# Will this change to a Trainium2 kernel pass its check?

The kernel runs 3 model parts in a row (bertl, mixerl, mpt1b) on the 8 cores of one Trainium2 chip. It is written with Tile and Bass and kept as a source tree under src/, which a build step joins into one file. The check builds it, runs it in the instruction-level simulator with the race detector on, and compares the outputs with a reference. The source before the change passes.

## The change

~~~diff
--- a/src/bertl/attention.py
+++ b/src/bertl/attention.py
@@ -89,29 +89,28 @@
     yield softmax.divide(k, sums[1], mix[:, :, 1, :], 6)
     softmax.send(k, 0)
     yield Done("mix0_sent")
-    yield Done("mix0", 3.5, 1.8)
+    yield Done("mix0", 2.0, 1.2)
 def owners(k):
     r = oproj.Rows(k, 0)
     yield qkv.augment(k, "q", 1, 128, 640)
-    for t in (1, 2, 3):
-        yield scores.one_tile(k, 1, scores.negated(k, 2), t)
-        if t == 1:
-            k.stream.catch_up(18, k.last_max, k.stream.EARLY)
-        yield k.warmer.step(3)
-        if t < 3:
-            yield k["rows"].spread(t - 1)
+    yield scores.one_tile(k, 1, scores.negated(k, 2), 1)
+    k.stream.catch_up(14, k.last_max, k.stream.EARLY)
+    yield k.warmer.step(3)
+    yield scores.one_tile(k, 1, scores.negated(k, 2), 2)
+    yield k["rows"].spread(0)
     k["columns_b"].flip()
     yield Step(pe=0.1, v=0.3, slack=0.3)
     yield Done("columns_b")
     yield Need("mix0")
     yield r.turn()
     yield Idle("v")
-    yield scores.one_tile(k, 1, scores.negated(k, 2), 4)
     for h in range(2):
+        yield scores.one_tile(k, 1, scores.negated(k, 2), 3 + h)
         yield from r.half(h)
     yield r.normalize()
     for h in range(2):
         yield scores.row(k, 2, (1, 5), h, "s", k.banks.misc)
+    yield k["rows"].spread(1)
     yield softmax.two_blocks(k, 0)
     yield softmax.two_blocks(k, 2)
     yield Idle("v")
--- a/src/bertl/ffn.py
+++ b/src/bertl/ffn.py
@@ -31,7 +31,7 @@
                 yield Done("part1_h2")
             if (n, h) == (1, 0):
                 put_off_down(k)
-                k.stream.catch_up(8, k.last_gelu, k.stream.EARLY)
+                k.stream.catch_up(12, k.last_gelu, k.stream.EARLY)
         yield Done(f"part{n}_up")
         for t in range(a, z):
             yield from down(k, "first", t, "vs")
@@ -50,7 +50,8 @@
     for t in range(4):
         if t == 2:
             yield Done("rest_half")
-            yield Need("delta_sent")
+        if t >= 2:
+            yield Need(("delta_sent", "h2_crit_sent")[t - 2])
         yield from down(k, "rest", t, "ss", 4)
     yield Need("m_crit_landed")
     yield send(k, "rest", 1, 2, 4, k["m_crit_landed"])
--- a/src/bertl/norm_m.py
+++ b/src/bertl/norm_m.py
@@ -23,7 +23,7 @@
     k.stream.catch_up(8, total.last, k.stream.EARLY)
     yield finish(k, "first", total, 96)
 def rest(k):
-    yield Need("m_crit_sent")
+    yield Need("m_rest_sent")
     total = None
     for t in range(4):
         if t % 2 == 0:
--- a/src/mixerl/channel_norm.py
+++ b/src/mixerl/channel_norm.py
@@ -11,14 +11,14 @@
     k["delta_in"].land()
     nc, x2, n = k.nc, k.keep("x2", k.buf("x2")), k.buf("nc")
     k.keep("x2_begun", nc.vector.tensor_tensor(out=x2, in0=k["y0_first"], in1=k["deltaR"].rearrange("p r c -> p (r c)"), op=ALU.add))
-    k.beside_channel_norm(k["x2_begun"])
+    k.warmer.emit(4, rhs=k["deltaR"].rearrange("p r c -> p (r c)")[:, :512])
     norm.normalize(k, n, x2, *norm.stats(k, x2, ROWS, EPS))
     yield Step(v=4.5)
     for i in range(2):
         dst = k.keep(f"h2_crit{i}", k.buf(f"h2_crit{i}"))
         k.keep(f"h2_crit{i}_in", rows_to_all(k, dst, n[i * OWN : (i + 1) * OWN, :]))
         yield Done(f"h2_crit{i}", 2.5, 1.2)
-    k.warmer.emit(8, rhs=n[:, :512])
+    yield Done("h2_crit_sent")
     ps, mine = flip(k, n, ROWS), k.keep("h2T_rest", k.buf("h2T_rest"))
     nc.vector.tensor_copy(out=mine, in_=ps[:, :, CRIT:])
     yield Step(pe=0.5, v=0.6)
@@ -26,6 +26,7 @@
     every = k.keep("h2_rest", k.buf("h2_rest"))
     arrival = to_all(k, every.rearrange("p r j t -> p r (j t)"), k["h2T_rest"].rearrange("p j t -> p (j t)"), after=after)
     k.keep("h2_rest_in", arrival)
+    k.behind_h2_rest()
 def residual(k):
     yield Need("h2_crit1")
     yield Idle("v")
--- a/src/schedule.py
+++ b/src/schedule.py
@@ -26,7 +26,7 @@
     first = lambda n, row, step, after=None: sent.append(
         Outgoing(k, k.buf(f"y0_all_first{n}"), k["y0_first"][32 * n : 32 * n + 32, :], y0, ((2, row, step),), after)
     )
-    k.beside_channel_norm = lambda begun: first(0, 1, 2, begun)
+    k.behind_h2_rest = lambda: first(0, 1, 2)
     yield Need("n3_sent")
     first(1, 0, 2)
     sent.append(Outgoing(k, k.buf("y1_all_crit"), k["y1_crit"], y1, ((2, 1, 2),)))
~~~

## Review

The diff moves the sending of y0_all_first0 behind h2_rest, moves score tiles in owners, replaces one Need name, adds a Need and a Done for h2_crit_sent, and changes the numbers of Done mix0. Which steps does src/schedule.py run, and where are beside_channel_norm and the sends placed?

~~~text
$ cat -n src/schedule.py | sed -n '1,80p'
1	from concourse import mybir
2	from src.bertl import attention, ffn as bffn, loads as bloads, norm_m, oproj, qkv
3	from src.common.outputs import Outgoing
4	from src.common.warm import Warmer
5	from src.common.weave import Alone, Done, Idle, Need, Weaver
6	from src.mixerl import channel_ffn, channel_norm, fold, loads as mloads, token_mix, token_norm
7	from src.mpt1b import fold as pfold, loads as ploads, mlp, norm as pnorm
8	ENGINES = {mybir.EngineType.PE, mybir.EngineType.Activation, mybir.EngineType.DVE, mybir.EngineType.SP}
9	def spine(k):
10	    yield from norm_m.first(k)
11	    yield from token_norm.lane(k)
12	    yield from token_mix.lane(k)
13	    yield from channel_norm.lane(k)
14	def tail(k):
15	    yield from channel_ffn.finish(k, "crit")
16	    yield from pnorm.lane(k)
17	def side_work(k):
18	    yield Need("columns_b")
19	    yield Need("mix1_sent")
20	    yield Idle("v")
21	    yield mloads.prepare(k)
22	    yield Idle("v")
23	    yield fold.fold(k)
24	def outputs(k):
25	    y0, y1, sent = k.outs[0], k.outs[1], []
26	    first = lambda n, row, step, after=None: sent.append(
27	        Outgoing(k, k.buf(f"y0_all_first{n}"), k["y0_first"][32 * n : 32 * n + 32, :], y0, ((2, row, step),), after)
28	    )
29	    k.beside_channel_norm = lambda begun: first(0, 1, 2, begun)
30	    yield Need("n3_sent")
31	    first(1, 0, 2)
32	    sent.append(Outgoing(k, k.buf("y1_all_crit"), k["y1_crit"], y1, ((2, 1, 2),)))
33	    first(2, 512, 1)
34	    yield Done("y0_out", 0, 8.7)
35	    yield Need("n3T")
36	    for x in sent:
37	        x.store()
38	    yield Need("m_rest_sent")
39	    yield Need("y0_rest")
40	    rest = Outgoing(k, k.buf("y0_all_rest"), k["y0_rest"], y0, ((4, 768, 1),))
41	    yield Done("y0_rest_out", 0, 5.7)
42	    yield Need("y1_rest")
43	    last = Outgoing(k, k.buf("y1_all_rest"), k["y1_rest"][32:, :], y1, ((2, 0, 2), (2, 512, 1)))
44	    yield Done("y1_out", 3.0, 5.7)
45	    rest.store()
46	    yield Need("p1")
47	    last.store()
48	    yield Need("y2_sent")
49	    for x in k["y2_sent"]:
50	        x.store()
51	def run(k):
52	    with k.tc.manual_schedule(engines=ENGINES):
53	        bloads.load_early(k)
54	        k.warmer = Warmer(k)
55	        qkv.make_room(k)
56	        k.warmer.emit(11)
57	        bloads.load_late(k)
58	        mloads.load_up(k)
59	        ploads.load_up(k)
60	        mloads.load_rest(k)
61	        Weaver(k.warmer).run([
62	            spine(k), tail(k), norm_m.rest(k), channel_ffn.finish(k, "rest"), outputs(k),
63	            Alone(attention.lane(k)), channel_ffn.crit(k), channel_norm.residual(k), mlp.turn(k), side_work(k), pfold.lane(k),
64	            oproj.rest(k), bffn.lane_first(k), bffn.send_half(k), bffn.lane_rest(k), channel_ffn.rest(k), mlp.lane(k),
65	        ])
~~~

The diff keeps the wait for delta_sent before rest tile 2 in src/bertl/ffn.py and adds one for h2_crit_sent before tile 3. In which order does the feed-forward lane send its parts?

~~~text
$ cat -n src/bertl/ffn.py | sed -n '1,75p'
1	from src.bertl.config import FIRST, HIDDEN_TILES, K_STEPS, PARTS, REST, SENDS, WIDTHS
2	from src.common.exchange import to_owners
3	from src.common.ffn import down_unit, up_unit
4	from src.common.tokens import OWN
5	from src.common.weave import Done, Need
6	from src.mpt1b.loads import put_off_down
7	def up_part(k, n, h, hid, at, each=8):
8	    x, w = k[f"x1_all{n}"], WIDTHS[n] // OWN
9	    out = hid[:, h, at : at + w, :].rearrange("p i (r q) -> p r i q", q=OWN)
10	    rhs = lambda j: x[:, :, j, :]
11	    return up_unit(k, k["w_up"], h, w * 128, rhs, K_STEPS, out, "p (r i q) -> p r i q", dict(r=8, q=OWN), k["b_up"], each)
12	def down(k, which, t, who, each=8):
13	    hid, part = k[f"hid_{which}"], k[f"part_{which}"]
14	    return down_unit(k, k["w_down"], lambda j: hid[:, j, t, :], HIDDEN_TILES, 0, part[:, t, :], who, each)
15	def send(k, which, n, a, z, after=None):
16	    rcv = k.keep(f"rcv_{which}{n}", k.buf(f"rcv_{which}{n}"))
17	    k.keep(f"rs_{which}{n}", to_owners(k, rcv, k[f"part_{which}"][:, a:z, :], "R (S q) i c -> S (R q) i c", after, q=OWN))
18	    return Done(f"b_{which}{n}", 2.6 if which == "first" else 5.0, 1.45 * (z - a))
19	def lane_first(k):
20	    sends = {z - 1: (n, a, z) for n, (a, z) in enumerate(SENDS)}
21	    for n in FIRST:
22	        _, a, z = PARTS[n]
23	        yield Need(f"x1_{n}")
24	        k[f"x1_in{n}"].land()
25	        if n == 0:
26	            for b in ("hid", "part"):
27	                k.keep(f"{b}_first", k.buf(f"{b}_first"))
28	        for h in range(HIDDEN_TILES):
29	            yield from up_part(k, n, h, k["hid_first"], a)
30	            if (n, h) == (1, 2):
31	                yield Done("part1_h2")
32	            if (n, h) == (1, 0):
33	                put_off_down(k)
34	                k.stream.catch_up(8, k.last_gelu, k.stream.EARLY)
35	        yield Done(f"part{n}_up")
36	        for t in range(a, z):
37	            yield from down(k, "first", t, "vs")
38	            if t in sends:
39	                yield send(k, "first", *sends[t])
40	    yield Done("first_done")
41	def lane_rest(k):
42	    for n in REST:
43	        yield Need(f"x1_{n}")
44	        k[f"x1_in{n}"].land()
45	        if n == REST[0]:
46	            for b in ("hid", "part"):
47	                k.keep(f"{b}_rest", k.buf(f"{b}_rest"))
48	        for h in range(HIDDEN_TILES):
49	            yield from up_part(k, n, h, k["hid_rest"], PARTS[n][1], 4)
50	    for t in range(4):
51	        if t == 2:
52	            yield Done("rest_half")
53	            yield Need("delta_sent")
54	        yield from down(k, "rest", t, "ss", 4)
55	    yield Need("m_crit_landed")
56	    yield send(k, "rest", 1, 2, 4, k["m_crit_landed"])
57	    yield Done("b_rest_sent")
58	def send_half(k):
59	    yield Need("rest_half")
60	    yield Need("tok_begun")
61	    yield send(k, "rest", 0, 0, 2, k["tok_begun"])
~~~

The diff changes the Need in norm_m.rest from m_crit_sent to m_rest_sent and the catch_up number in attention and ffn. What does norm_m read after that Need?

~~~text
$ cat -n src/bertl/norm_m.py | sed -n '1,60p'
1	from src.bertl.config import EPS, SENDS
2	from src.common import norm
3	from src.common.reduce import OwnerSum
4	from src.common.weave import Done, Idle, Need, Step
5	def finish(k, which, total, rows):
6	    n2, y0 = k.buf(f"n2_{which}"), k.keep(f"y0_{which}", k.buf(f"y0_{which}"))
7	    v = total.value()
8	    mean, rstd = norm.stats(k, v, rows, EPS)
9	    if which == "rest":
10	        k.stream.catch_up(4, k.last_stats)
11	    norm.affine(k, y0, v, mean, rstd, k["row_gm"][:rows, :], k["row_bm"][:rows, :], n2[:rows, :])
12	    return Step(v=4.2)
13	def first(k):
14	    yield Need("x1c2")
15	    yield Need("first_done")
16	    total = OwnerSum(k, 96, 7)
17	    yield total.add_flipped(k["x1c"])
18	    for n, (a, z) in enumerate(SENDS):
19	        yield Need(f"b_first{n}")
20	        k[f"rs_first{n}"].land()
21	        for t in range(a, z):
22	            yield total.add_tile(t, k[f"rcv_first{n}"][:, t - a, :])
23	    k.stream.catch_up(8, total.last, k.stream.EARLY)
24	    yield finish(k, "first", total, 96)
25	def rest(k):
26	    yield Need("m_crit_sent")
27	    total = None
28	    for t in range(4):
29	        if t % 2 == 0:
30	            yield Need(f"b_rest{t // 2}")
31	            k[f"rs_rest{t // 2}"].land()
32	        if total is None:
33	            total = OwnerSum(k, 64, 5)
34	            yield total.add_flipped(k["x1r"])
35	        yield total.add_tile(t, k[f"rcv_rest{t // 2}"][:, t % 2, :])
36	    yield Need("n3_sent")
37	    yield Idle("v")
38	    yield finish(k, "rest", total, 64)
39	    yield Done("y0_rest")
~~~

src/schedule.py runs channel_ffn.crit and channel_ffn.rest beside norm_m.rest. Which sends and Needs stand there around m_rest_sent?

~~~text
$ cat -n src/mixerl/channel_ffn.py | sed -n '1,75p'
1	from concourse import mybir
2	from src.common.exchange import to_owners
3	from src.common.ffn import down_unit, up_unit
4	from src.common.flip import flip
5	from src.common.reduce import OwnerSum
6	from src.common.weave import Done, Need, Only, Step
7	from src.mixerl import channel_norm
8	from src.mixerl.config import CRIT, HIDDEN_TILES, K_STEPS, ROWS
9	TILES = {"crit": (0, 2), "rest": (2, 6)}
10	def crit(k):
11	    hid, part, turned = (k.keep(f"{b}_crit", k.buf(f"{b}_crit")) for b in ("hid2", "part2", "h2T"))
12	    yield Need("h2_crit0")
13	    yield Only(True)
14	    yield from turn(k, 0, turned)
15	    channel_norm.send_rest(k, k.last_turned)
16	    yield Done("h2_rest_sent")
17	    yield Done("h2_rest", 3.0, 6.5)
18	    for i in range(2):
19	        for h in range(HIDDEN_TILES):
20	            rhs, out = lambda j: turned[:, i, j, :], hid[:, h, i : i + 1, :]
21	            yield from up_unit(k, k["w_cup"], h, 128, rhs, K_STEPS, out, "p (i t) -> p i t", dict(i=1), k["b_fold"])
22	        if i == 0:
23	            yield from turn(k, 1, turned)
24	        yield from down(k, "crit", i, "vs", 8)
25	        yield send(k, "crit", i, i + 1, 2.3)
26	    yield Only(False)
27	    yield Done("m_crit_sent")
28	def turn(k, i, turned):
29	    yield Need(f"h2_crit{i}")
30	    k[f"h2_crit{i}_in"].land()
31	    k.last_turned = k.nc.vector.tensor_copy(out=turned[:, i, :, :], in_=flip(k, k[f"h2_crit{i}"][:, 0, :], 128))
32	    k.warmer.emit(3 * (i == 0))
33	    yield Step(pe=0.55, v=0.75)
34	def rest(k):
35	    yield Need("h2_rest")
36	    k["h2_rest_in"].land()
37	    hid, every = k.keep("hid2_rest", k.buf("hid2_rest")), k["h2_rest"]
38	    k.keep("part2_rest", k.buf("part2_rest"))
39	    for h in range(HIDDEN_TILES):
40	        rhs, out = lambda j: every[:, :, j, :], hid[:, h, :, :].rearrange("p i (r q) -> p r i q", q=16)
41	        yield from up_unit(k, k["w_cup"], h, 512, rhs, K_STEPS, out, "p (r i q) -> p r i q", dict(r=8, q=16), k["b_fold"], 4)
42	    for t in range(4):
43	        yield from down(k, "rest", t, "ss", 4)
44	    yield send(k, "rest", 0, 4, 3.0)
45	    yield Done("m_rest_sent")
46	def down(k, which, t, who, each):
47	    hid, part = k[f"hid2_{which}"], k[f"part2_{which}"]
48	    return down_unit(k, k["w_cdown"], lambda j: hid[:, j, t, :], HIDDEN_TILES, 0, part[:, t, :], who, each)
49	def send(k, which, a, z, lag):
50	    rcv = k.keep(f"rcv2_{which}{a}", k.buf(f"rcv2_{which}{a}"))
51	    k.keep(f"rs2_{which}{a}", to_owners(k, rcv, k[f"part2_{which}"][:, a:z, :], "R (S q) i c -> S (R q) i c", q=16))
52	    return Done(f"m_{which}{z - 1}", lag, 1.5 * (z - a))
53	def finish(k, which):
54	    a, z = TILES[which]
55	    lo, hi = (0, CRIT) if which == "crit" else (CRIT, ROWS)
56	    yield Need("x2")
57	    yield Need(f"m_{which}{0 if which == 'crit' else z - a - 1}")
58	    total = OwnerSum(k, hi, z - a)
59	    for t in range(z - a):
60	        if which == "crit":
61	            yield Need(f"m_{which}{t}")
62	            k[f"rs2_crit{t}"].land()
63	        elif t == 0:
64	            k["rs2_rest0"].land()
65	        yield total.add_tile(lo // 16 + t, k[f"rcv2_crit{t}"][:, 0, :] if which == "crit" else k["rcv2_rest0"][:, t, :])
66	    if which == "crit":
67	        k.keep("m_crit_landed", total.last)
68	        yield Done("m_crit_landed")
69	    y1 = k.keep(f"y1_{which}", k.buf(f"y1_{which}"))
70	    k.nc.vector.tensor_tensor(out=y1, in0=total.value(), in1=k["x2"][:hi, :], op=mybir.AluOpType.add)
71	    yield Step(v=1.3)
72	    yield Done(f"y1_{which}")
~~~

The diff changes the catch_up numbers and moves a spread on the keep named rows in src/bertl/attention.py. Where are catch_up and spread defined, and which code reads the rows that spread fills?

~~~text
$ grep -rnE 'spread|"rows"|row_[a-z]+|catch_up|last_max|last_gelu|class Columns|class Rows|last_stats' src
src/bertl/norm_m.py:10:        k.stream.catch_up(4, k.last_stats)
src/bertl/norm_m.py:11:    norm.affine(k, y0, v, mean, rstd, k["row_gm"][:rows, :], k["row_bm"][:rows, :], n2[:rows, :])
src/bertl/norm_m.py:23:    k.stream.catch_up(8, total.last, k.stream.EARLY)
src/bertl/plan.py:59:    "row_gm": Buf((96, 1024), A, "p.up"),
src/bertl/plan.py:60:    "row_bm": Buf((96, 1024), A, "p.up"),
src/bertl/attention.py:99:            k.stream.catch_up(18, k.last_max, k.stream.EARLY)
src/bertl/attention.py:102:            yield k["rows"].spread(t - 1)
src/bertl/ffn.py:34:                k.stream.catch_up(8, k.last_gelu, k.stream.EARLY)
src/bertl/scores.py:13:    k.last_max = k.nc.vector.tensor_reduce(out=out, in_=scores, axis=axis, op=ALU.max, negate=True)
src/bertl/loads.py:19:    vectors = {"row_gm": w["bertl_g_m"], "row_bm": w["bertl_b_m"], "row_gt": w["mixerl_g_t0"], "row_bt": w["mixerl_b_t0"]}
src/bertl/loads.py:20:    k.keep("rows", RowVectors(k, {**vectors, "row_bcd": w["mixerl_b_c0down"]}, nc.gpsimd))
src/bertl/oproj.py:12:class Rows:
src/common/norm.py:11:        self.k.last_stats = self.k.nc.vector.bn_stats(out=self.st[: self.rows, self.n, :], in_=x)
src/common/stream.py:33:    def catch_up(self, n, after, used=LATE):
src/common/rows.py:8:    def spread(self, i):
src/common/columns.py:3:class Columns:
src/common/ffn.py:12:    k.last_gelu = k.nc.scalar.activation(out=out, in_=src, func=ACT.Gelu_apprx_tanh, bias=0.0 if bias is None else bias[:, h : h + 1], scale=1.0)
src/mixerl/plan.py:9:    "row_gt": Buf((96, 1024), "norm", T),
src/mixerl/plan.py:10:    "row_bt": Buf((96, 1024), "norm", T),
src/mixerl/plan.py:11:    "row_bcd": Buf((96, 1024), "norm", Y),
src/mixerl/channel_norm.py:33:    k.nc.vector.tensor_tensor(out=x2, in0=x2, in1=k["row_bcd"][:ROWS, :], op=ALU.add)
src/mixerl/token_norm.py:8:        yield k["rows"].spread(i)
src/mixerl/token_norm.py:11:    norm.affine(k, h, y0, mean, rstd, k["row_gt"][:ROWS, :], k["row_bt"][:ROWS, :], tmp)
src/mixerl/token_norm.py:15:    yield k["rows"].spread(4)
~~~

The grep showed catch_up defined at src/common/stream.py line 33. What does its count mean, and which loads does it release or tie to the given instruction?

~~~text
$ cat -n src/common/stream.py | sed -n '1,80p'
1	from itertools import groupby
2	from src.common.order import wait_for
3	class Load:
4	    def __init__(self, out, in_, tile=None):
5	        self.out, self.in_, self.tile = out, in_, out if tile is None else tile
6	def issue(k, loads, engine=None):
7	    for x in loads:
8	        (engine or k.nc.sync).dma_start(out=x.out, in_=x.in_)
9	class Stream:
10	    EARLY, LATE = 6, 3
11	    def __init__(self, k):
12	        self.k, self.queue, self.n, self.used = k, [], 0, self.EARLY
13	        self.ring = [k.tc.alloc_semaphore(f"stream{x}") for x in range(self.EARLY)]
14	    def add(self, loads, after=None):
15	        for tile, group in groupby(loads, key=lambda x: id(x.tile)):
16	            self.section(list(group), after)
17	    def section(self, loads, after):
18	        k, tile, turns = self.k, loads[0].tile, {}
19	        done = {}
20	        with k.tc.tile_critical(name=f"load{self.n}", done=done) as section:
21	            for x in loads:
22	                landed = self.ring[self.n % self.used]
23	                self.n += 1
24	                if landed in turns:
25	                    k.nc.sync.wait_ge(landed, 16 * turns[landed])
26	                turns[landed] = turns.get(landed, 0) + 1
27	                k.nc.sync.dma_start(out=x.out, in_=x.in_).then_inc(landed, 16)
28	            done.update({(sem, 16 * n): [tile] for sem, n in turns.items()})
29	        if after is not None:
30	            wait_for(k, section, after, "the links have room then")
31	    def put_off(self, loads):
32	        self.queue += loads
33	    def catch_up(self, n, after, used=LATE):
34	        self.used = used
35	        self.add(self.queue[:n], after)
36	        del self.queue[:n]
37	def by_partition(k, name, weight):
38	    t = k.keep(name, k.buf(name))
39	    return [Load(t, weight.rearrange("(p j) n -> p j n", p=128))]
40	def by_rows(k, name, weight, parts=1, slot=0):
41	    t = k.keep(name, k.buf(name, slot))
42	    view = weight.rearrange("(j p) n -> p j n", p=128)
43	    n = view.shape[1]
44	    step = n // parts
45	    return [Load(t[:, a : a + step, :], view[:, a : a + step, :], t) for a in range(0, n, step)]
~~~

Line 35 of src/common/stream.py takes the first n queued loads in order, so moving four of them later matters. Which loads are put off, in which order, and on which tiles?

~~~text
$ grep -rnE 'put_off|by_rows|by_partition|stream\.|Load\(' src
src/mpt1b/loads.py:7:        loads += [Load(t[:, j, a : a + run], view[:, x * steps + j, a : a + run], t) for j in range(steps) for a in range(0, n, run)]
src/mpt1b/loads.py:11:    k.stream.add(loads[:12])
src/mpt1b/loads.py:12:    k.stream.put_off(loads[12:])
src/mpt1b/loads.py:13:def put_off_down(k):
src/mpt1b/loads.py:14:    k.stream.put_off(pieces(k, "w_pdown", "mpt1b_w_down"))
src/bertl/norm_m.py:10:        k.stream.catch_up(4, k.last_stats)
src/bertl/norm_m.py:23:    k.stream.catch_up(8, total.last, k.stream.EARLY)
src/bertl/inputs.py:10:    return [Load(k["x"][t], tile_rows(k.ins["bertl_x"], t)) for t in range(5)]
src/bertl/inputs.py:13:    issue(k, [Load(k["x1"][:, a:z, :], view[:, a:z, :]) for a, z in ((0, 2), (2, 5))])
src/bertl/attention.py:99:            k.stream.catch_up(18, k.last_max, k.stream.EARLY)
src/bertl/ffn.py:6:from src.mpt1b.loads import put_off_down
src/bertl/ffn.py:33:                put_off_down(k)
src/bertl/ffn.py:34:                k.stream.catch_up(8, k.last_gelu, k.stream.EARLY)
src/bertl/loads.py:5:from src.common.stream import Load, by_partition, by_rows, issue
src/bertl/loads.py:10:    wq, wk, wv = (by_partition(k, f"w_{n}", w[f"bertl_w_{n}"]) for n in "qkv")
src/bertl/loads.py:21:    issue(k, by_rows(k, "w_o", w["bertl_w_o"], 2))
src/bertl/loads.py:22:    issue(k, by_rows(k, "w_up", w["bertl_w_up"]) + by_rows(k, "w_down", w["bertl_w_down"]))
src/bertl/loads.py:27:        own = [Load(t[i * OWN : (i + 1) * OWN, :], own_rows(k.ins["bertl_x"], tile, pid)) for i, tile in enumerate(range(*tiles))]
src/bertl/loads.py:28:        issue(k, own + [Load(t[n : n + 1, :], k.ins["bertl_b_o"][:].partition_broadcast(1))], k.nc.gpsimd)
src/common/stream.py:31:    def put_off(self, loads):
src/common/stream.py:37:def by_partition(k, name, weight):
src/common/stream.py:39:    return [Load(t, weight.rearrange("(p j) n -> p j n", p=128))]
src/common/stream.py:40:def by_rows(k, name, weight, parts=1, slot=0):
src/common/stream.py:45:    return [Load(t[:, a : a + step, :], view[:, a : a + step, :], t) for a in range(0, n, step)]
src/common/rows.py:7:        issue(k, [Load(self.raw[i : i + 1, :], v.rearrange("(o d) -> o d", o=1)) for i, v in enumerate(vectors.values())], engine)
src/common/columns.py:10:            loads.append(Load(self.raw[self.at : self.at + n, :], v.rearrange("(j p) -> j p", p=128)))
src/mixerl/loads.py:2:from src.common.stream import Load, by_rows
src/mixerl/loads.py:7:    k.stream.add([Load(raw[:, :256], vec[:512].rearrange("(r q) -> r q", r=2), raw), Load(raw[:, 256:], vec[512:].rearrange("(r q) -> r q", r=2), raw)])
src/mixerl/loads.py:8:    k.stream.add(by_rows(k, "w_cup", k.ins["mixerl_w_c0up"], 4))
src/mixerl/loads.py:13:    k.stream.put_off([Load(tu[:, i, :], tile_rows(view, i), tu) for i in range(6)])
src/mixerl/loads.py:14:    k.stream.put_off(by_rows(k, "w_td", w["mixerl_w_td0"], 4))
src/mixerl/loads.py:15:    k.stream.put_off(by_rows(k, "w_cdown", w["mixerl_w_c0down"], 4))
~~~

The grep showed row_gm and row_bm in src/bertl/plan.py, lines 59 and 60. Which bertl buffers end at tok, chan or mffn?

~~~text
$ cat -n src/bertl/plan.py | sed -n '1,75p'
1	from src.bertl.config import FIRST, HEAD, HEADS, OWNED, REST, SEG, SENDS, WIDTHS
2	from src.common.arena import F32, Buf
3	from src.common.tokens import OWN
4	A, Z = "att", "oproj"
5	LAST = ("oproj", "ffn")
6	BUFFERS = {
7	    "x0": Buf((128, 5, 1024), "load", "proj"),
8	    "x1": Buf((128, 5, 1024), "load", "proj"),
9	    "xT0": Buf((128, 8, SEG), "load", "att"),
10	    "xT1": Buf((128, 8, SEG), "load", "oproj"),
11	    "zeros": Buf((128, 512), "load", "end"),
12	    "w_q": Buf((128, 8, 128), "load", "proj"),
13	    "w_k": Buf((128, 8, 128), "load", "proj"),
14	    "w_v": Buf((128, 8, 128), "load", "oproj"),
15	    "rows_a": Buf((16, 128), "load", "proj"),
16	    "rows_b": Buf((96, 128), "load", "oproj"),
17	    "cols_a": Buf((128, 16), "load", "end", F32),
18	    "cols_b": Buf((128, 96), "load", "end", F32),
19	    "b_q8": Buf((128, 1), "load", "proj", F32),
20	    "qT": Buf((128, SEG), "proj", Z, slots=2),
21	    "kT": Buf((128, SEG), "proj", Z, slots=2),
22	    "qA": Buf((128, HEADS, SEG), "proj", Z, slots=2),
23	    "kA": Buf((128, HEADS, SEG), "proj", Z, slots=2),
24	    "vA": Buf((128, 5, HEADS, HEAD + 1), "proj", Z, slots=2),
25	    "mx": Buf((128, 4, HEADS, 2), "proj", Z, F32),
26	    "mx5": Buf((128, HEADS, 2), "proj", Z, F32),
27	    "negm": Buf((128, 5, HEADS), "proj", Z, slots=3),
28	    "pT": Buf((128, HEADS * 5, SEG), "proj", Z),
29	    "pT5": Buf((128, HEADS * 5, 128), "proj", Z),
30	    "rsum": Buf((128, 6), "proj", Z, F32, slots=4),
31	    **{f"mix{g}": Buf((128, n // OWN, HEADS, HEAD), "proj", "ffn") for g, n in enumerate(OWNED)},
32	    **{f"mixR{g}": Buf((n, 8, 128), "load", LAST[g]) for g, n in enumerate(OWNED)},
33	    **{f"mixT{g}": Buf((128, 8, n), A, LAST[g]) for g, n in enumerate(OWNED)},
34	    "w_o": Buf((128, 8, 1024), "load", LAST[1]),
35	    **{f"x_own{g}": Buf((n + 1, 1024), "load", LAST[g]) for g, n in enumerate(OWNED)},
36	    "n1_0": Buf((OWNED[0], 1024), A, LAST[0]),
37	    "n1_1": Buf((128, 512), A, LAST[1]),
38	    "x1_tmp_rest": Buf((128, 8, OWNED[1]), A, "ffn", F32),
39	    **{f"x1_tmp{n}": Buf((128, 8, w), A, LAST[0], F32) for n, w in enumerate(WIDTHS[:3])},
40	    **{f"x1T{n}": Buf((128, 8, WIDTHS[n]), A, "norm") for n in FIRST},
41	    "x1T_rest": Buf((128, len(REST), 8, WIDTHS[REST[0]]), A, "p.up"),
42	    "x1c": Buf((128, 8, OWNED[0]), A, "norm"),
43	    **{f"x1_all{n}": Buf((128, 8, 8, w), A if n in FIRST else "ffn", "ffn" if n in FIRST else "chan") for n, w in enumerate(WIDTHS)},
44	    "w_up": Buf((128, 8, 512), "load", "chan"),
45	    "w_down": Buf((128, 4, 1024), "load", "chan"),
46	    "x1r": Buf((128, 8, OWNED[1]), A, "p.up"),
47	    "hid_first": Buf((128, 4, 6, 128), "ffn", "ffn"),
48	    "part_first": Buf((128, 6, 1024), "ffn", "norm"),
49	    **{f"rcv_first{n}": Buf((128, z - a, 1024), "ffn", "norm") for n, (a, z) in enumerate(SENDS)},
50	    "hid_rest": Buf((128, 4, 4, 128), "norm", "chan"),
51	    "part_rest": Buf((128, 4, 1024), "norm", "p.up"),
52	    **{f"rcv_rest{n}": Buf((128, 2, 1024), "tok", "p.up") for n in range(2)},
53	    "n2_first": Buf((96, 1024), "norm", "norm", F32),
54	    "n2_rest": Buf((64, 1024), "mffn", "p.up", F32),
55	    "y0_first": Buf((96, 1024), "norm", "end"),
56	    "y0_rest": Buf((64, 1024), "mffn", "end"),
57	    **{f"y0_all_first{n}": Buf((128, 2, 1024), ("tok", "mffn", "mffn")[n], "end") for n in range(3)},
58	    "y0_all_rest": Buf((128, 4, 1024), "p.up", "end"),
59	    "row_gm": Buf((96, 1024), A, "p.up"),
60	    "row_bm": Buf((96, 1024), A, "p.up"),
61	}
~~~

Line 12 of src/mpt1b/loads.py puts off loads from 12 on. How many loads are these, and does a boundary at 14 split a tile?

~~~text
$ cat -n src/mpt1b/loads.py | sed -n '1,20p'
1	from src.common.stream import Load
2	def pieces(k, name, weight, run=1024):
3	    view = k.ins[weight].rearrange("(j p) n -> p j n", p=128)
4	    steps, n, loads = view.shape[1] // 4, view.shape[2], []
5	    for x in range(4):
6	        t = k.keep(f"{name}{x}", k.buf(f"{name}{x}"))
7	        loads += [Load(t[:, j, a : a + run], view[:, x * steps + j, a : a + run], t) for j in range(steps) for a in range(0, n, run)]
8	    return loads
9	def load_up(k):
10	    loads = pieces(k, "w_pup", "mpt1b_w_up")
11	    k.stream.add(loads[:12])
12	    k.stream.put_off(loads[12:])
13	def put_off_down(k):
14	    k.stream.put_off(pieces(k, "w_pdown", "mpt1b_w_down"))
15	class Parts:
16	    def __init__(self, k, name, n, steps):
17	        self.parts, self.each = [k[f"{name}{x}"] for x in range(n)], steps // n
18	    def __getitem__(self, at):
19	        p, j, cols = at
20	        return self.parts[j // self.each][p, j % self.each, cols]
~~~

The piece counts were not shown. norm_m.rest now opens OwnerSum after m_rest_sent. Which bank does OwnerSum hold?

~~~text
$ cat -n src/common/reduce.py | sed -n '1,50p'
1	from src.common.weave import Step, mm
2	class OwnerSum:
3	    def __init__(self, k, rows, left):
4	        self.k, self.rows, self.left, self.ps = k, rows, left, k.banks.pair()
5	        self.begun = False
6	    def add(self, lhs, rhs):
7	        self.left -= 1
8	        for h in range(2):
9	            self.last = self.k.nc.tensor.matmul(
10	                self.ps[: self.rows, h, :], lhsT=lhs, rhs=rhs[:, h * 512 : (h + 1) * 512], start=not self.begun, stop=self.left == 0
11	            )
12	        self.begun = True
13	        return Step(pe=mm(2, 512))
14	    def add_flipped(self, xT):
15	        self.left -= 1
16	        for j in range(8):
17	            at, begins = (j % 4) * 128, not self.begun and j % 4 == 0
18	            self.k.nc.tensor.matmul(
19	                self.ps[: self.rows, j // 4, at : at + 128], lhsT=xT[:, j, :], rhs=self.k.consts.eye, start=begins, stop=False
20	            )
21	        self.begun = True
22	        return Step(pe=mm(8, 128))
23	    def add_tile(self, i, rhs):
24	        return self.add(self.k.consts.pick(i, self.rows), rhs)
25	    def value(self):
26	        return self.ps[: self.rows, :, :].rearrange("p h c -> p (h c)")
~~~

src/bertl/plan.py ends x1r, row_gm, rcv_rest and n2_rest at p.up, while norm_m.rest now starts later. Which buffers start after p.up, and how many pieces has each weight?

~~~text
$ cat -n src/mpt1b/plan.py | sed -n '1,40p'
1	from src.common.arena import Buf
2	from src.mpt1b.config import CHUNKS, ROWS
3	BUFFERS = {
4	    **{f"w_pup{n}": Buf((128, 4, 1024), "load", "end" if n < 2 else "norm") for n in range(4)},
5	    **{f"w_pdown{n}": Buf((128, 2, 2048), "ffn", "end") for n in range(4)},
6	    "n3": Buf((ROWS, 1024), "mffn", "mffn"),
7	    "n3T": Buf((128, 8, 256), "mffn", "p.down"),
8	    "n3_all": Buf((128, 2, 1024), "chan", "p.up"),
9	    "hid3T": Buf((128, 8, 2, 128), "p.up", "p.down"),
10	    **{f"part3{c}": Buf((128, 2, w), "p.down", "end") for c, (_, w) in enumerate(CHUNKS)},
11	    **{f"rcv3{c}": Buf((128, 2, w), "mffn", "end") for c, (_, w) in enumerate(CHUNKS)},
12	    **{f"y2{c}": Buf((ROWS, w), "p.down", "end") for c, (_, w) in enumerate(CHUNKS)},
13	    **{f"y2_all{c}": Buf((128, 2, w), "p.up", "end") for c, (_, w) in enumerate(CHUNKS)},
14	}
~~~

src/mpt1b/plan.py shows hid3T from p.up, and src/schedule.py runs mlp.lane. At which point of mlp.lane are the buffers made that could lie over those of norm_m.rest?

~~~text
$ cat -n src/mpt1b/mlp.py | sed -n '1,60p'
1	from concourse import mybir
2	from src.common.exchange import to_owners
3	from src.common.flip import flip_tiles
4	from src.common.mm import chain
5	from src.common.outputs import Outgoing
6	from src.common.pipeline import Pipeline
7	from src.common.weave import Done, Need, Step, mm
8	from src.mpt1b.config import CHUNKS, HIDDEN_TILES, K_STEPS, ROWS, UP_TILES
9	from src.mpt1b.loads import Parts
10	BEHIND = 2
11	def turn(k):
12	    yield Need("n3")
13	    k["n3_in"].land()
14	    yield from flip_tiles(k, k["n3_all"], k.keep("n3T", k.buf("n3T")))
15	    k.keep("n3_turned", k.last_turned)
16	    yield Done("n3T")
17	def lane(k):
18	    yield Need("n3T")
19	    yield Need("w_pup")
20	    turned, hid, pipe = k["n3T"], k.buf("hid3T"), Pipeline(k, "mlp")
21	    w_up, w_down = Parts(k, "w_pup", 2, K_STEPS), Parts(k, "w_pdown", 4, HIDDEN_TILES)
22	    order = ("p (i t) -> p i t", dict(i=2))
23	    for lo in range(0, HIDDEN_TILES, UP_TILES):
24	        units = []
25	        for h in range(lo, lo + UP_TILES):
26	            pairs = [(w_up[:, j, h * 128 : (h + 1) * 128], turned[:, j, :]) for j in range(K_STEPS)]
27	            units.append((pairs, 256, hid[:, h, :, :], order))
28	        pipe.up(units, [turned, *w_up.parts], hid)
29	        yield Step(pe=mm(8 * UP_TILES, 256), s=UP_TILES * 0.5, slack=1.0)
30	    k.keep("y2_sent", [])
31	    for c, (lo, width) in enumerate(CHUNKS):
32	        part = k.buf(f"part3{c}")
33	        chains = [[(hid[:, j, t, :], w_down[:, j, lo : lo + width]) for j in range(HIDDEN_TILES)] for t in range(2)]
34	        pipe.down(chains, width, [hid, *w_down.parts], [(part, part[:, t, :]) for t in range(2)])
35	        yield Step(pe=mm(16, width), v=0.65, s=0.65, slack=0.6)
36	        rcv = k.keep(f"rcv3{c}", k.buf(f"rcv3{c}"))
37	        k.keep(f"rs3_{c}", to_owners(k, rcv, part, "R (S q) i c -> S (R q) i c", q=16))
38	        yield Done(f"p{c}", 2.8, width / 340)
39	        if c >= BEHIND:
40	            yield total(k, c - BEHIND)
41	    for c in range(len(CHUNKS) - BEHIND, len(CHUNKS)):
42	        yield total(k, c)
43	    yield Done("y2_sent")
44	def total(k, c):
45	    (lo, width), rcv = CHUNKS[c], k[f"rcv3{c}"]
46	    k[f"rs3_{c}"].land()
47	    ps, y2 = k.banks.single()[:ROWS, :width], k.buf(f"y2{c}")
48	    chain(k, ps, [(k.consts.pick(t, ROWS), rcv[:, t, :]) for t in range(2)])
49	    y1 = k["y1_crit"][:ROWS, lo % 1024 : lo % 1024 + width]
50	    k.nc.vector.tensor_tensor(out=y2, in0=ps, in1=y1, op=mybir.AluOpType.add)
51	    k["y2_sent"].append(Outgoing(k, k.buf(f"y2_all{c}"), y2, k.outs[2][:, lo : lo + width], ((2, 0, 1),)))
52	    return Step(pe=mm(2, width), v=0.7, slack=0.7)
~~~

OwnerSum holds one pair bank. With the runs of 1024 columns in src/mpt1b/loads.py, the shapes in src/mpt1b/plan.py give four pieces per w_pup and w_pdown tile; part3 and y2 start at p.down, and mlp.lane makes part3 after its up steps. Does the changed kernel pass?

## Verdict

1. Stream: the queue holds w_pup3 (4), w_tu (6), w_td (4), w_cdown (4). catch_up(14) ends exactly before w_cdown; catch_up(12) takes it plus 8 w_pdown pieces. No tile is split, and 14+12 equals 18+8, so later sections are unchanged. channel_ffn.down reads w_cdown. Closed on counts; semaphore reuse inside the library was not read.
2. ffn rest tile 3 waits for h2_crit_sent, given by the spine, which does not need that tile; hid_rest and w_down end at chan, and the tile likely precedes mffn buffers.
3. norm_m.rest waits for m_rest_sent, which does not need it; it holds a pair for less time. part3, from p.down, is made after the mlp up steps. This order weighs most: estimated, not proven, but likely right.

Forecast: passes.

## The check

~~~text
tile_stack_bertl_mixerl_mpt1b.py: 49 modules, 1668 lines
Relative error of output 0 in the simulator: 4.077e-03
Relative error of output 1 in the simulator: 5.290e-03
Relative error of output 2 in the simulator: 6.012e-03
1 passed
~~~

## What the pass rests on

The check passed, with relative errors of 4.077e-03, 5.290e-03 and 6.012e-03. The stream counts add up, but they say nothing about the order of the moved score tiles. Does scores.row fail when the maxima of tile 4 come only after it?

The change puts one_tile 3 and 4 inside the loop of r.half in owners, still ahead of scores.row(k, 2, (1, 5)). That program order guards negm slot 2: one_tile writes negm[:, t, h], and scores.row transposes tiles 1 to 4 of it for row HEAD of qA1. The patch keeps tile 3 in place and moves tile 4 alone behind the scores.row loop. The transpose of tile 4 should then read columns of negm that nothing has written.

~~~diff
--- a/src/bertl/attention.py
+++ b/src/bertl/attention.py
@@ -105,11 +105,13 @@
     yield r.turn()
     yield Idle("v")
     for h in range(2):
-        yield scores.one_tile(k, 1, scores.negated(k, 2), 3 + h)
+        if h == 0:
+            yield scores.one_tile(k, 1, scores.negated(k, 2), 3)
         yield from r.half(h)
     yield r.normalize()
     for h in range(2):
         yield scores.row(k, 2, (1, 5), h, "s", k.banks.misc)
+    yield scores.one_tile(k, 1, scores.negated(k, 2), 4)
     yield k["rows"].spread(1)
     yield softmax.two_blocks(k, 0)
     yield softmax.two_blocks(k, 2)
~~~

The build should accept the order, and the simulator should stop on a PE transpose in src/bertl/scores.py line 65 that reads uninitialized bytes of negm in tile 4.

~~~text
tile_stack_bertl_mixerl_mpt1b.py: 49 modules, 1670 lines
E   concourse.bass_interp.WorkerFailure: Worker process crashed during simulation: 1 (exit code 1), 2 (exit code 1), 3 (exit code 1), 4 (exit code 1), 5 (exit code 1), 6 (exit code 1), 7 (exit code 1), 8 (exit code 1)
E   Worker 1 raised bass_rust.NonfiniteError: misc_890 has 128 nan elements, 25%
E   caused by RuntimeError: in instruction I-895: OpDebugInfo(OpDebugInfoData { op_name: None, tensorizer_id: None, filename: Some("tile_stack_bertl_mixerl_mpt1b.py"), lineno: Some(902), bass_funcname: Some("bertl_scores__row"), kernel_name: Some("test_tile_stack_bertl_mixerl_mpt1b:timed_kernel"), 
E   (The other workers' errors are in this exception's `raised`, and on stderr.)
1 failed
~~~

## Why

The changed kernel passed, with three relative errors of at most 6.012e-03. In src/bertl/attention.py, owners still issues one_tile for tiles 3 and 4, which writes their maxima to negm slot 2, before scores.row transposes negm tiles 1 to 4 into a misc bank. The break run moved only tile 4 behind the scores.row loop. Worker 1 then raised NonfiniteError in bertl_scores__row: misc_890 had 128 nan elements, 25%, which fits one of four tiles; the forecast had named uninitialized bytes of negm instead. The runs do not isolate the stream counts, the moved spread, the later y0_all_first0 send or the changed Needs and Dones.

In these runs, the order with the maxima of tile 4 issued before scores.row held, and the order with them issued after it failed.

Read before the verdict: src/schedule.py:1-80, src/bertl/ffn.py:1-75, src/bertl/norm_m.py:1-60, src/mixerl/channel_ffn.py:1-75, src/common/stream.py:1-80, src/bertl/plan.py:1-75, src/mpt1b/loads.py:1-20, src/common/reduce.py:1-50, src/mpt1b/plan.py:1-40, src/mpt1b/mlp.py:1-60.
